# Will this change to a Trainium2 kernel pass its check?

The kernel runs 3 model parts in a row (stable3, qwenmoe, mobilellm) on the 8 cores of one Trainium2 chip. It is written with Tile and Bass and kept as a source tree under src/, which a build step joins into one file. The check builds it, runs it in the instruction-level simulator with the race detector on, and compares the outputs with a reference. The source before the change passes.

## The change

~~~diff
--- a/src/common/consts.py
+++ b/src/common/consts.py
@@ -12,20 +12,26 @@
     return t == OWN * (core // 2) + i
 class Consts:
     def __init__(self, k, extra):
+        self.k, self.at = k, {}
         named = tables() | extra
         data = np.concatenate([named[n] for n in named], axis=1).astype(ml_dtypes.bfloat16)
         table = k.nc.inline_tensor(data, name="ones_and_zeros")
-        tile, self.ones = k.buf("consts"), k.buf("ones")
-        k.nc.scalar.dma_start(tile[:], table[:, :])
-        k.nc.vector.memset(self.ones[:], 1.0)
-        k.nc.vector.memset(k.buf("one")[:], 1.0)
-        k.nc.vector.memset(k.buf("eps")[:], EPS)
+        k.nc.scalar.dma_start(k.buf("consts")[:], table[:, :])
+        for name, value in (("ones", 1.0), ("one", 1.0), ("eps", EPS)):
+            k.nc.vector.memset(k.buf(name)[:], value)
         at = 0
         for n in named:
-            width = named[n].shape[1]
-            setattr(self, n, tile[:, at : at + width])
-            at += width
+            self.at[n] = (at, at + named[n].shape[1])
+            at += named[n].shape[1]
         rows = k.nc.inline_tensor(picks().astype(ml_dtypes.bfloat16), name="row_picks")
-        self.pick_pair = k.buf("picks")[:]
-        k.nc.gpsimd.dma_start(self.pick_pair, rows[k.ds(k.pid, 1), :, :].rearrange("o t i -> (o t) i"))
+        k.nc.gpsimd.dma_start(k.buf("picks")[:], rows[k.ds(k.pid, 1), :, :].rearrange("o t i -> (o t) i"))
+    def __getattr__(self, name):
+        lo, hi = self.at[name]
+        return self.k.buf("consts")[:, lo:hi]
+    @property
+    def ones(self):
+        return self.k.buf("ones")
+    @property
+    def pick_pair(self):
+        return self.k.buf("picks")[:]
 
--- a/src/common/kernel.py
+++ b/src/common/kernel.py
@@ -1,20 +1,25 @@
 import concourse.bass as bass
 from src.common.arena import BANK
+from src.common.types import LANES
 class Kernel:
     def __init__(self, tc, ins, outs, arena):
         self.tc, self.nc, self.ins, self.outs, self.arena = tc, tc.nc, ins, outs, arena
-        self.sbuf = self.psum = self.const = self.stream = None
+        self.sbuf = self.psum = self.const = self.stream = self.pid = None
         self.tiles, self.turn = {}, 0
+        self.touched = self.section = None
+        self.lanes = {lane: tc.alloc_semaphore(f"lane_{lane}") for lane in LANES}
         self.ds = bass.ds
+    def touch(self, tile):
+        if self.touched is not None:
+            self.touched[id(tile)] = tile
+        return tile
     def buf(self, name):
         if name not in self.tiles:
             shape, dtype, _, _ = self.arena.want[name]
             self.tiles[name] = self.sbuf.tile(list(shape), dtype, name=name, offset=self.arena.at[name])
-        return self.tiles[name]
-    def sbuf_const(self, name, shape, dtype):
-        return self.buf(name)
+        return self.touch(self.tiles[name])
     def bank(self, name, shape, dtype, bank):
-        return self.psum.tile(list(shape), dtype, name=name, offset=bank * BANK)
+        return self.touch(self.psum.tile(list(shape), dtype, name=name, offset=bank * BANK))
     def evac(self, out, in_, engine=None):
         self.turn += 1
         if (engine or ("dve", "act")[self.turn % 2]) == "dve":
--- /dev/null
+++ b/src/common/section.py
@@ -0,0 +1,31 @@
+from src.common.types import LANES
+class Section:
+    def __init__(self, k, name):
+        self.k, self.name = k, name
+        self.counts, self.seen, self.done, self.freed = {}, {}, {}, set()
+    def __enter__(self):
+        self.k.touched, self.k.section = {}, self
+        self.block = self.k.tc.tile_critical(name=self.name, done=self.done)
+        self.block.__enter__()
+        return self
+    def mark(self, lane, inst):
+        inst.then_inc(self.k.lanes[lane], 1)
+        self.counts[lane] = self.counts.get(lane, 0) + 1
+        return lane, self.counts[lane]
+    def wait(self, lane, *marks):
+        for other, n in marks:
+            if self.seen.get((lane, other), 0) < n:
+                getattr(self.k.nc, LANES[lane]).wait_ge(self.k.lanes[other], n)
+                self.seen[lane, other] = n
+    def free(self, tile, *marks):
+        self.freed.add(id(tile))
+        for lane, n in marks:
+            self.done.setdefault((self.k.lanes[lane], n), []).append(tile)
+    def __exit__(self, *error):
+        if not error[0]:
+            for lane, n in self.counts.items():
+                rest = [tile for tile in self.k.touched.values() if id(tile) not in self.freed]
+                self.done.setdefault((self.k.lanes[lane], n), []).extend(rest)
+        self.k.touched = self.k.section = None
+        return self.block.__exit__(*error)
+
--- a/src/common/stream.py
+++ b/src/common/stream.py
@@ -17,14 +17,14 @@
     def tile(self, one):
         at = self.place(per_partition(one.shape, one.dtype))
         return self.k.sbuf.tile(list(one.shape), one.dtype, name=one.name, offset=at)
-    def load(self, loads, window=IN_FLIGHT):
+    def load(self, loads):
         for one in loads:
             tile = self.tiles[one.name] = self.tile(one)
-            sem = self.sems[self.count % window]
+            sem = self.sems[self.count % IN_FLIGHT]
             self.count += 1
             with self.k.tc.tile_critical(name=f"load_{one.name}", done={(sem, 16 * len(one.pieces)): [tile]}):
                 for view, src in one.pieces:
                     self.k.nc.sync.dma_start(view(tile), src).then_inc(sem, 16)
     def __getitem__(self, name):
-        return self.tiles[name]
+        return self.k.touch(self.tiles[name])
 
--- a/src/common/types.py
+++ b/src/common/types.py
@@ -7,5 +7,6 @@
 ENGINE = mybir.EngineType
 CORES = 8
 EVERY_CORE = [list(range(CORES))]
+LANES = {"pe": "tensor", "act": "scalar", "dve": "vector", "pool": "gpsimd"}
 SIZE = {BF16: 2, F32: 4}
 
--- a/src/qwenmoe/config.py
+++ b/src/qwenmoe/config.py
@@ -5,7 +5,7 @@
 BLOCKS = EXPERTS + 1
 K = WIDTH // 128
 STEP = 16
-LOADS = (4, 4, 2, 1)
+LOADS = (2, 2, 2, 2)
 PARTS = [(0, 112), (112, 112), (224, 128)]
 CHUNKS = [(x, part) for x in range(BLOCKS) for part in range(len(PARTS))]
 PASS_ON = 1152
--- a/src/schedule.py
+++ b/src/schedule.py
@@ -71,7 +71,7 @@
         s_down.run(k)
         s_hand.scatter(k, parts)
         rows = Spread(k, k.buf("q_y0")[:])
-        load(q_plan.gate_up(k, 0) + q_plan.gate_up(k, 1), window=2)
+        load(q_plan.gate_up(k, 0) + q_plan.gate_up(k, 1))
         s_hand.spread(k, rows)
         parts = Spread(k, k.buf("q_recv")[:])
         m_enter.rotation(k)
--- a/src/stable3/down.py
+++ b/src/stable3/down.py
@@ -1,12 +1,19 @@
+from src.common.section import Section
 from src.common.types import F32
 from src.stable3.config import BANK, BANKS, CHUNKS, TOKENS
 def run(k):
-    hidT, part = k.buf("s_hidT"), k.buf("s_part")
-    banks = [k.bank(f"s_down_ps{n}", (TOKENS, BANK), F32, 3 + n) for n in range(BANKS)]
-    for c, (_, rows) in enumerate(CHUNKS):
-        w = k.stream[f"s_down{c}"]
+    with Section(k, "s_down") as s:
+        hidT, part = k.buf("s_hidT"), k.buf("s_part")
+        banks = [k.bank(f"s_down_ps{n}", (TOKENS, BANK), F32, 3 + n) for n in range(BANKS)]
+        ready = []
+        for c, (_, rows) in enumerate(CHUNKS):
+            w, last = k.stream[f"s_down{c}"], c == len(CHUNKS) - 1
+            for n, ps in enumerate(banks):
+                mm = k.nc.tensor.matmul(ps[:], hidT[0:rows, c, :], w[:, n * BANK : (n + 1) * BANK], start=c == 0, stop=last)
+                ready += [s.mark("pe", mm)] if last or n == BANKS - 1 else []
+            s.free(w, ready[-1])
         for n, ps in enumerate(banks):
-            k.nc.tensor.matmul(ps[:], hidT[0:rows, c, :], w[:, n * BANK : (n + 1) * BANK], start=c == 0, stop=c == len(CHUNKS) - 1)
-    for n, ps in enumerate(banks):
-        k.evac(part[:, n * BANK : (n + 1) * BANK], ps[:])
+            lane = ("dve", "act")[n % 2]
+            s.wait(lane, ready[n - BANKS])
+            s.mark(lane, k.evac(part[:, n * BANK : (n + 1) * BANK], ps[:], lane))
 
--- a/src/stable3/gate_up.py
+++ b/src/stable3/gate_up.py
@@ -1,22 +1,29 @@
+from src.common.section import Section
 from src.common.types import ACT, F32
 from src.stable3.config import CHUNKS, K, STEP, TOKENS
 PER_BANK = 5
+PARTS = ((0, PER_BANK), (PER_BANK, len(CHUNKS)))
 def run(k):
-    hT = k.buf("s_hT")
-    ps = {}
-    for i, name in enumerate(("gate", "up")):
-        for b in range(2):
-            ps[name, b] = k.bank(f"s_{name}_ps{b}", (128, PER_BANK, TOKENS), F32, 2 * i + b)
-    for j in range(K):
-        for name in ("gate", "up"):
-            w = k.stream[f"s_{name}{j // STEP}"]
-            for c, (at, _) in enumerate(CHUNKS):
-                out = ps[name, c // PER_BANK][:, c % PER_BANK, :]
-                first, last = c % PER_BANK == 0, c in (PER_BANK - 1, len(CHUNKS) - 1)
-                k.nc.tensor.matmul(out, w[:, j % STEP, at : at + 128], hT[:, j, :], start=first and j == 0, stop=last and j == K - 1)
-    sg, hidT = k.buf("s_sg"), k.buf("s_hidT")
-    for b, (lo, hi) in enumerate(((0, PER_BANK), (PER_BANK, len(CHUNKS)))):
-        n = hi - lo
-        k.nc.scalar.activation(sg[:, lo:hi, :], ps["gate", b][:, 0:n, :], ACT.Silu)
-        k.nc.vector.tensor_mul(hidT[:, lo:hi, :], ps["up", b][:, 0:n, :], sg[:, lo:hi, :])
+    with Section(k, "s_gate_up") as s:
+        hT, sg, hidT = k.buf("s_hT"), k.buf("s_sg"), k.buf("s_hidT")
+        ps = {}
+        for i, name in enumerate(("gate", "up")):
+            for b in range(2):
+                ps[name, b] = k.bank(f"s_{name}_ps{b}", (128, PER_BANK, TOKENS), F32, 2 * i + b)
+        for j in range(K):
+            for name in ("gate", "up"):
+                w = k.stream[f"s_{name}{j // STEP}"]
+                for c, (at, _) in enumerate(CHUNKS):
+                    first, last = c % PER_BANK == 0, c in (PER_BANK - 1, len(CHUNKS) - 1)
+                    out = ps[name, c // PER_BANK][:, c % PER_BANK, :]
+                    mm = k.nc.tensor.matmul(out, w[:, j % STEP, at : at + 128], hT[:, j, :], start=first and j == 0, stop=last and j == K - 1)
+                if j % STEP == STEP - 1:
+                    read = s.mark("pe", mm)
+                    s.free(w, read)
+        s.wait("act", read)
+        s.wait("dve", read)
+        for b, (lo, hi) in enumerate(PARTS):
+            silu = s.mark("act", k.nc.scalar.activation(sg[:, lo:hi, :], ps["gate", b][:, 0 : hi - lo, :], ACT.Silu))
+            s.wait("dve", silu)
+            s.mark("dve", k.nc.vector.tensor_mul(hidT[:, lo:hi, :], ps["up", b][:, 0 : hi - lo, :], sg[:, lo:hi, :]))
 
~~~

## Review

The diff removes the window argument of Stream.load and takes every semaphore from the ring by IN_FLIGHT, and it makes __getitem__ call touch. Starting from that hunk: how does src/common/stream.py place the tiles, how many semaphores does the ring hold, and on what does each load complete?

~~~text
$ cat -n src/common/stream.py | sed -n '1,40p'
1	from src.common.arena import per_partition
2	IN_FLIGHT = 8
3	class Load:
4	    def __init__(self, name, shape, dtype, pieces):
5	        self.name, self.shape, self.dtype, self.pieces = name, shape, dtype, pieces
6	class Stream:
7	    def __init__(self, k, base, size):
8	        self.k, self.base, self.end, self.at = k, base, base + size, base
9	        self.tiles, self.count = {}, 0
10	        self.sems = [k.tc.alloc_semaphore(f"stream{i}") for i in range(IN_FLIGHT)]
11	    def place(self, size):
12	        size = -(-size // 32) * 32
13	        if self.at + size > self.end:
14	            self.at = self.base
15	        at, self.at = self.at, self.at + size
16	        return at
17	    def tile(self, one):
18	        at = self.place(per_partition(one.shape, one.dtype))
19	        return self.k.sbuf.tile(list(one.shape), one.dtype, name=one.name, offset=at)
20	    def load(self, loads, window=IN_FLIGHT):
21	        for one in loads:
22	            tile = self.tiles[one.name] = self.tile(one)
23	            sem = self.sems[self.count % window]
24	            self.count += 1
25	            with self.k.tc.tile_critical(name=f"load_{one.name}", done={(sem, 16 * len(one.pieces)): [tile]}):
26	                for view, src in one.pieces:
27	                    self.k.nc.sync.dma_start(view(tile), src).then_inc(sem, 16)
28	    def __getitem__(self, name):
29	        return self.tiles[name]
~~~

Lines 2-27 show a ring: place wraps to base at line 14, eight semaphores exist, and each load completes on one semaphore at 16 per piece. They do not show what waits. The diff drops window=2 in src/schedule.py. Which loads stand before and after that call, and which readers lie between them?

~~~text
$ cat -n src/schedule.py | sed -n '1,80p'
1	import src.mobilellm.cache as m_cache
2	import src.mobilellm.config as m_config
3	import src.mobilellm.enter as m_enter
4	import src.mobilellm.finish as m_finish
5	import src.mobilellm.mix as m_mix
6	import src.mobilellm.mlp as m_mlp
7	import src.mobilellm.out_proj as m_out
8	import src.mobilellm.plan as m_plan
9	import src.mobilellm.qkv as m_qkv
10	import src.mobilellm.scores as m_scores
11	import src.mobilellm.tables as m_tables
12	import src.qwenmoe.down as q_down
13	import src.qwenmoe.enter as q_enter
14	import src.qwenmoe.gate_up as q_gate_up
15	import src.qwenmoe.hand_over as q_hand
16	import src.qwenmoe.norm as q_norm
17	import src.qwenmoe.plan as q_plan
18	import src.stable3.down as s_down
19	import src.stable3.gate_up as s_gate_up
20	import src.stable3.hand_over as s_hand
21	import src.stable3.norm as s_norm
22	import src.stable3.plan as s_plan
23	from src.common.arena import Arena
24	from src.common.consts import Consts
25	from src.common.exchange import Spread
26	from src.common import gains, norms
27	from src.common.kernel import Kernel
28	from src.common.stream import Stream
29	from src.common.to_first import Gather
30	from src.common.types import ACT, BF16, ENGINE, F32
31	STAGES = ["start", "s_norm", "s_gate_up", "s_down", "s_hand", "q_norm", "q_gate_up", "q_down", "q_hand", "m_qkv", "m_scores", "m_mix", "m_out", "m_mlp", "m_finish", "end"]
32	RING = 136 * 1024
33	LIMIT = 207 * 1024
34	ORDERED = {ENGINE.PE, ENGINE.Activation, ENGINE.DVE, ENGINE.Pool, ENGINE.SP}
35	def plan():
36	    a = Arena(STAGES, RING, LIMIT)
37	    a.add("consts", (128, 128 + 12 + 512 + 12 + 256), BF16, "start", "end")
38	    a.add("picks", (96, 12), BF16, "start", "end")
39	    a.add("one", (128, 1), F32, "start", "end")
40	    a.add("eps", (128, 1), F32, "start", "end")
41	    gains.buffers(a)
42	    a.add("gains", (128, gains.COLUMNS), F32, "s_norm", "end")
43	    a.add("ones", (128, 128), BF16, "start", "end")
44	    s_plan.buffers(a)
45	    q_plan.buffers(a)
46	    m_plan.buffers(a)
47	    a.solve()
48	    return a
49	def run(tc, ins, outs):
50	    k = Kernel(tc, ins, outs, plan())
51	    with tc.tile_pool(name="sbuf", bufs=1) as k.sbuf, tc.psum_pool(name="psum", bufs=1) as k.psum, tc.manual_schedule(engines=ORDERED):
52	        k.stream = Stream(k, 0, RING)
53	        load = k.stream.load
54	        s_norm.load(k)
55	        k.pid = k.nc.gpsimd.partition_id()
56	        gains.load(k)
57	        k.const = Consts(k, m_tables.tables())
58	        load(s_plan.gate_up(k))
59	        q_enter.load(k)
60	        s_hand.load(k)
61	        m_enter.load(k)
62	        parts = Spread(k, k.buf("s_recv")[0:96, :])
63	        norms.use_roots(k)
64	        s_norm.run(k)
65	        gains.run(k)
66	        s_norm.transpose(k)
67	        q_enter.gates(k)
68	        s_gate_up.run(k)
69	        norms.use_roots(k)
70	        load(s_plan.down(k))
71	        s_down.run(k)
72	        s_hand.scatter(k, parts)
73	        rows = Spread(k, k.buf("q_y0")[:])
74	        load(q_plan.gate_up(k, 0) + q_plan.gate_up(k, 1), window=2)
75	        s_hand.spread(k, rows)
76	        parts = Spread(k, k.buf("q_recv")[:])
77	        m_enter.rotation(k)
78	        q_norm.run(k)
79	        q_gate_up.run(k, 0)
80	        q_gate_up.run(k, 1)
~~~

Line 74 loads Qwen gate_up sets 0 and 1 after s_down.run, and lines 79-80 read them; line 70 loads down after s_gate_up.run. The diff also turns LOADS into (2, 2, 2, 2). From q_plan at line 17: how does src/qwenmoe/plan.py cut pieces from LOADS, and do they still cover every K column?

~~~text
$ cat -n src/qwenmoe/plan.py | sed -n '1,55p'
1	from src.common.stream import Load
2	from src.common.types import BF16, F32
3	from src.qwenmoe.config import BLOCK, CHUNKS, EXPERTS, K, LOADS, OWN, PARTS, PASS_ON, STEP, TOKENS, WIDTH
4	def buffers(a):
5	    a.add("q_gates16", (TOKENS, EXPERTS), BF16, "start", "s_gate_up")
6	    a.add("q_gates", (128, EXPERTS, TOKENS), F32, "s_norm", "q_gate_up")
7	    a.add("q_y0", (TOKENS, 2560), BF16, "s_hand", "end")
8	    a.add("q_c", (TOKENS, WIDTH), BF16, "q_norm", "q_norm")
9	    a.add("q_sq", (TOKENS, WIDTH), BF16, "q_norm", "q_norm")
10	    a.add("q_stat", (TOKENS, 4), F32, "q_norm", "q_norm")
11	    a.add("q_xT", (128, K, TOKENS), BF16, "q_norm", "q_gate_up")
12	    a.add("q_sg", (128, 2, len(PARTS), TOKENS), F32, "q_gate_up", "q_gate_up")
13	    a.add("q_up", (128, 2, len(PARTS), TOKENS), F32, "q_gate_up", "q_gate_up")
14	    a.add("q_hidT", (128, len(CHUNKS), TOKENS), BF16, "q_gate_up", "m_out")
15	    a.add("q_twice", (128, len(CHUNKS), TOKENS), BF16, "q_gate_up", "q_down")
16	    a.add("q_part", (TOKENS, PASS_ON), BF16, "q_down", "q_hand")
17	    a.add("q_recv", (TOKENS, PASS_ON), BF16, "start", "q_hand")
18	    a.add("q_rest", (TOKENS, WIDTH), BF16, "q_hand", "m_finish")
19	    a.add("q_recv2", (TOKENS, WIDTH), BF16, "m_out", "m_finish")
20	    a.add("q_own", (OWN, WIDTH), BF16, "m_out", "end")
21	    a.add("q_y1", (TOKENS, WIDTH), BF16, "q_hand", "end")
22	def gate_up(k, x):
23	    out, n = [], K // LOADS[x]
24	    for name, shared in (("gate", "w_sg"), ("up", "w_su")):
25	        w = k.ins[f"qwenmoe_w_{name}"][x, :, :] if x < EXPERTS else k.ins[f"qwenmoe_{shared}"][:, :]
26	        w = w.rearrange("(p r) f -> p r f", r=STEP)
27	        for s in range(LOADS[x]):
28	            out.append(Load(f"q_{name}{x}_{s}", (128, n, BLOCK), BF16, [(lambda t: t[:], w[:, s * n : (s + 1) * n, :])]))
29	    return out
30	def down(k, name, lo, hi):
31	    out = []
32	    for x, part in CHUNKS:
33	        first, n = PARTS[part]
34	        src = k.ins["qwenmoe_w_down"][x, :, lo:hi] if x < EXPERTS else k.ins["qwenmoe_w_sd"][:, lo:hi]
35	        out.append(Load(f"q_{name}{x}_{part}", (n, hi - lo), BF16, [(lambda t: t[:], src[first : first + n, :])]))
36	    return out
~~~

The same hunk in src/qwenmoe/config.py sets LOADS beside K, STEP and BLOCKS. Which files use LOADS or STEP, and what are the widths behind K?

~~~text
$ grep -rnE 'LOADS|STEP\b|^WIDTH|^K =|^EXPERTS|^BLOCKS|^TOKENS|^CHUNKS|^BANKS?\b|^PARTS|k\.stream\[|window|sbuf_const|stream = ' src
src/qwenmoe/down.py:7:    return k.stream["q_{}{}_{}".format(name, *CHUNKS[c])]
src/qwenmoe/norm.py:6:from src.qwenmoe.config import K, STEP, TOKENS, WIDTH
src/qwenmoe/norm.py:26:            to_columns(k, ps[:, i, :], c[:, rows.columns(first + i, STEP)], TOKENS)
src/qwenmoe/config.py:1:TOKENS = 96
src/qwenmoe/config.py:2:WIDTH = 2048
src/qwenmoe/config.py:3:EXPERTS = 3
src/qwenmoe/config.py:5:BLOCKS = EXPERTS + 1
src/qwenmoe/config.py:6:K = WIDTH // 128
src/qwenmoe/config.py:7:STEP = 16
src/qwenmoe/config.py:8:LOADS = (4, 4, 2, 1)
src/qwenmoe/config.py:9:PARTS = [(0, 112), (112, 112), (224, 128)]
src/qwenmoe/config.py:10:CHUNKS = [(x, part) for x in range(BLOCKS) for part in range(len(PARTS))]
src/qwenmoe/config.py:12:BANK = 384
src/qwenmoe/hand_over.py:4:BANK = 512
src/qwenmoe/plan.py:3:from src.qwenmoe.config import BLOCK, CHUNKS, EXPERTS, K, LOADS, OWN, PARTS, PASS_ON, STEP, TOKENS, WIDTH
src/qwenmoe/plan.py:23:    out, n = [], K // LOADS[x]
src/qwenmoe/plan.py:26:        w = w.rearrange("(p r) f -> p r f", r=STEP)
src/qwenmoe/plan.py:27:        for s in range(LOADS[x]):
src/qwenmoe/gate_up.py:2:from src.qwenmoe.config import EXPERTS, K, LOADS, PARTS, TOKENS
src/qwenmoe/gate_up.py:9:            w, row = k.stream[f"q_{name}{x}_{j * LOADS[x] // K}"], j % (K // LOADS[x])
src/stable3/down.py:7:        w = k.stream[f"s_down{c}"]
src/stable3/norm.py:6:from src.stable3.config import K, STEP, TOKENS, WIDTH
src/stable3/norm.py:8:PARTS = 5
src/stable3/norm.py:30:            to_columns(k, ps[:, i, :], c[:, rows.columns(first + i, STEP)], TOKENS)
src/stable3/config.py:1:TOKENS = 96
src/stable3/config.py:2:WIDTH = 2560
src/stable3/config.py:4:K = WIDTH // 128
src/stable3/config.py:5:STEP = 5
src/stable3/config.py:6:CHUNKS = [(0, 128), (128, 128), (256, 128), (384, 128), (512, 112), (624, 112), (736, 128)]
src/stable3/config.py:8:BANK = 512
src/stable3/config.py:9:BANKS = WIDTH // BANK
src/stable3/plan.py:3:from src.stable3.config import CHUNKS, HIDDEN, K, OWN, STEP, TOKENS, WIDTH
src/stable3/plan.py:17:    out, step = [], 128 * STEP
src/stable3/plan.py:18:    for s in range(K // STEP):
src/stable3/plan.py:20:            src = k.ins[f"stable3_w_{name}"][s * step : (s + 1) * step, :].rearrange("(p r) f -> p r f", r=STEP)
src/stable3/plan.py:21:            out.append(Load(f"s_{name}{s}", (128, STEP, HIDDEN), BF16, [(lambda t: t[:], src)]))
src/stable3/gate_up.py:2:from src.stable3.config import CHUNKS, K, STEP, TOKENS
src/stable3/gate_up.py:12:            w = k.stream[f"s_{name}{j // STEP}"]
src/stable3/gate_up.py:16:                k.nc.tensor.matmul(out, w[:, j % STEP, at : at + 128], hT[:, j, :], start=first and j == 0, stop=last and j == K - 1)
src/mobilellm/mix.py:16:    raw, v, pT, pnT, mix, mixT = k.stream["m_vraw"], k.buf("m_v"), k.buf("m_pT"), k.buf("m_pnT"), k.buf("m_mix"), k.buf("m_mixT")
(74 lines in all)
~~~

The grep showed LOADS used in src/qwenmoe/plan.py:23-28 and src/qwenmoe/gate_up.py:9; with K 16 both give eight rows a tile, so the pieces cover K. stable3 has STEP 5 and K 20. Section hands Tile an empty done dict filled later and reuses lane semaphores: where does lib define tile_critical and its done handling?

~~~text
$ grep -rnE 'tile_critical|done\b.*(dict|sem|items|threshold)|_critical\b.*def|def .*critical|def manual_schedule' lib/concourse
(library or docs, not printed)
~~~

The grep pointed to the tile_critical declaration at lib/concourse/tile_rust.pyi:849, its done parameter at 854, and wait_critical_data_deps at 847. What does that declaration say of when done is read, of reaching thresholds and clearing between sections, and of waiting for tiles the body touches, on which engines?

~~~text
$ cat -n lib/concourse/tile_rust.pyi | sed -n '840,918p'
(library or docs, not printed)
~~~

The declaration gives only types: done maps a semaphore and a value to a list, and says nothing of reading time, clearing or waits. Which docs lines state how the thresholds of tile_critical with done release tiles, and how its semaphores restart?

~~~text
$ grep -rnE 'done=|done\[|`done`|tile_critical.*(clear|wait|semaphore|zero|slot)' docs
(library or docs, not printed)
~~~

The grep pointed to docs/trainium-docs/programming-models/02-tile.md:135-160: values count from a section's entry, sections may share a semaphore, and a tile under several keys needs all of them. Does that section also say how readiness is waited for at entry, and what waits inside a body need?

~~~text
$ cat -n docs/trainium-docs/programming-models/02-tile.md | sed -n '116,176p'
(library or docs, not printed)
~~~

Lines 147-161 show done read at section close, counts taken from entry, Tile waiting for inputs, and increments waiting on earlier counts; so lanes restart safely. Open: the ring at stream.py:13-14, where new LOADS may shift wraps over unread tiles; evac's return; q_gate_up order. From src/schedule.py:80, which loads follow, and behind which readers?

~~~text
$ cat -n src/schedule.py | sed -n '79,130p'
79	        q_gate_up.run(k, 0)
80	        q_gate_up.run(k, 1)
81	        for x in (2, 3):
82	            load(q_plan.gate_up(k, x))
83	            q_gate_up.run(k, x)
84	        load(q_plan.down(k, "down", 0, 1152))
85	        s_hand.store(k, k.buf("q_y0"))
86	        norms.use_roots(k)
87	        q_down.first(k)
88	        load(m_plan.cache(k, "k"))
89	        load(m_plan.qk(k))
90	        q_hand.send(k, parts)
91	        halves = Spread(k, k.buf("m_zs")[:])
92	        m_enter.clear(k)
93	        load(m_plan.cache(k, "v"))
94	        load(m_plan.v(k))
95	        load(m_plan.out(k))
96	        q_down.Rest(k, 0).step()
97	        for b in range(m_cache.BATCHES):
98	            m_cache.run(k, b)
99	        q_down.Rest(k, 1).step()
100	        m_qkv.norm(k, q_hand.hand_over(k, m_config.STEP))
101	        m_qkv.products(k)
102	        m_qkv.rotate(k)
103	        m_scores.run(k)
104	        third = q_down.Rest(k, 2)
105	        m_mix.transpose(k)
106	        m_qkv.values(k)
107	        k.nc.scalar.preload_act_table(ACT.Silu)
108	        m_mix.run(k)
109	        load(m_plan.mlp(k, ("gate", "up")))
110	        load(q_plan.down(k, "late", 1152, 2048))
111	        load(m_plan.mlp(k, ("down",)))
112	        m_out.run(k, halves)
113	        rest = Spread(k, k.buf("q_recv2")[:], stream="rows")
114	        third.step()
115	        q_down.Rest(k, 3).step()
116	        q_down.Rest(k, 4).step()
117	        q_hand.scatter_rows(k, rest)
118	        last = Gather(k, k.buf("m_parts")[:])
119	        m_mlp.norm(k)
120	        m_mlp.products(k)
121	        m_mlp.down(k)
122	        m_finish.send(k, last)
123	        rest = Gather(k, k.buf("q_y1")[:], stream="rows")
124	        q_hand.rows(k)
125	        q_hand.send_rows(k, rest)
126	        m_finish.run(k)
127	        q_hand.store(k)
~~~

Lines 81-83 run each later set after its load, and 84-127 list the rest; ring offsets still need widths. Hazards held open: wraps, a removed sbuf_const or window user, evac returning nothing to mark, other users of stream semaphores. Which src lines use sbuf_const, window, sems or tile_critical, set HIDDEN and BLOCK, or return evac's instruction?

~~~text
$ grep -rnE 'sbuf_const|window=|stream\.load|\bsems\[|HIDDEN =|BLOCK =|return self\.nc|self\.nc\.(scalar|vector)|tile_critical|Load\(f?"s_down|const\.(k|at)\b|def tables|"s_(sg|hidT|hT|part)",' src
src/qwenmoe/config.py:4:BLOCK = 352
src/stable3/config.py:3:HIDDEN = 864
src/stable3/plan.py:10:    a.add("s_hT", (128, K, TOKENS), BF16, "s_norm", "s_gate_up")
src/stable3/plan.py:11:    a.add("s_sg", (128, len(CHUNKS), TOKENS), F32, "s_gate_up", "s_gate_up")
src/stable3/plan.py:12:    a.add("s_hidT", (128, len(CHUNKS), TOKENS), BF16, "s_gate_up", "s_down")
src/stable3/plan.py:13:    a.add("s_part", (TOKENS, WIDTH), BF16, "s_down", "s_hand")
src/stable3/plan.py:27:        out.append(Load(f"s_down{c}", (n, WIDTH), BF16, [(lambda t: t[:], src)]))
src/mobilellm/config.py:12:HIDDEN = 384
src/mobilellm/tables.py:3:def tables():
src/schedule.py:53:        load = k.stream.load
src/schedule.py:74:        load(q_plan.gate_up(k, 0) + q_plan.gate_up(k, 1), window=2)
src/common/stream.py:20:    def load(self, loads, window=IN_FLIGHT):
src/common/stream.py:23:            sem = self.sems[self.count % window]
src/common/stream.py:25:            with self.k.tc.tile_critical(name=f"load_{one.name}", done={(sem, 16 * len(one.pieces)): [tile]}):
src/common/consts.py:6:def tables():
src/common/kernel.py:14:    def sbuf_const(self, name, shape, dtype):
src/common/kernel.py:21:            return self.nc.vector.tensor_copy(out, in_)
src/common/kernel.py:22:        return self.nc.scalar.copy(out, in_)
~~~

evac returns its instruction (kernel.py:21-22); sbuf_const and window have no other src user; stream.py:23 alone indexes sems. stable3's HIDDEN is 864 and qwenmoe's BLOCK 352. The stable3 gate_up and down run functions call buf and bank inside the Section's critical body, unlike stream.py:22-25, which places before entry. What do the docs say of allocating a pool tile inside a section?

~~~text
$ grep -rnE '(critical|section|body).{0,160}(alloc|\.tile\(|offset=|slot|release)|(alloc|\.tile\(|offset=|slot|release).{0,160}(critical section|tile_critical|a section|the body)' docs/trainium-docs/programming-models/02-tile.md
(library or docs, not printed)
~~~

No line printed from that docs file forbids a pool tile placed inside a section, so that point stays open, likely allowed. The earlier grep pointed to src/qwenmoe/gate_up.py:9 as the only indexer of gate and up tiles by LOADS. Does its loop pick the right tile and row for n of 8, for sets 2 and 3 too?

~~~text
$ cat -n src/qwenmoe/gate_up.py | sed -n '1,40p'
1	from src.common.types import ACT, F32
2	from src.qwenmoe.config import EXPERTS, K, LOADS, PARTS, TOKENS
3	def run(k, x):
4	    nc, xT = k.nc, k.buf("q_xT")
5	    ps, n = {}, len(PARTS)
6	    for i, name in enumerate(("gate", "up")):
7	        ps[name] = k.bank(f"q_{name}_ps{x}", (128, n, TOKENS), F32, 2 * (x % 2) + i)
8	        for j in range(K):
9	            w, row = k.stream[f"q_{name}{x}_{j * LOADS[x] // K}"], j % (K // LOADS[x])
10	            for c, (at, _) in enumerate(PARTS):
11	                nc.tensor.matmul(ps[name][:, c, :], w[:, row, at : at + 128], xT[:, j, :], start=j + c == 0, stop=j + c == K + n - 2)
12	    sg, up = k.buf("q_sg")[:, x % 2, :, :], k.buf("q_up")[:, x % 2, :, :]
13	    hidT, twice = (k.buf(name)[:, x * n : (x + 1) * n, :] for name in ("q_hidT", "q_twice"))
14	    nc.scalar.activation(sg, ps["gate"][:], ACT.Silu)
15	    if x < EXPERTS:
16	        nc.vector.tensor_mul(up, ps["up"][:], k.buf("q_gates")[:, x : x + 1, :].to_broadcast([128, n, TOKENS]))
17	        nc.vector.tensor_mul(hidT, up, sg)
18	    else:
19	        nc.vector.tensor_mul(hidT, ps["up"][:], sg)
20	    for half in range(2):
21	        to = twice.rearrange("p c (g h i) -> p c g h i", g=4, h=2)[:, :, :, half, :]
22	        nc.gpsimd.tensor_copy(to, hidT[:, :, 0:48].rearrange("p c (g i) -> p c g i", g=4))
~~~

The row loop answers yes: gate_up.py:9 takes tile j*2//16 and row j%8, matching plan.py:28 for all four sets. Ring, lane counts, evac and semaphores close on printed lines; placing tiles inside a section body stays open, likely harmless. Does the changed kernel build, run without a race and match the reference?

## Verdict

1. The change puts stable3 gate_up and down into Sections with explicit marks, cuts each Qwen gate and up matrix into two loads, and drops window=2.
2. Before, Tile ordered the matmuls, evacuations and reuse. Now act and dve wait on pe, dve waits on each Silu, and each evacuation waits for its bank's last matmul. kernel.py:21-22 return the instruction to mark.
3. Lane counts restart in s_down. For a listed semaphore, 02-tile.md:147 and 157 count values from entry, shift the body's own wait_ge and hold this core's increments for the previous section's count; done is read at close. Closed.
4. Ring, the weightiest risk: 8*8640 + 7*5120 + 4*5632 = 127488 of 139264. Set 1 fits two tiles of 5632 to 138752, then wraps; the old four of 2816 ended at the same byte. Sets 1, 2 and 3 then end at 11264, 33792 and 56320 as before. Those bytes held s_gate and s_up weights, read at schedule.py:68 before line 74, and freed at their last matmul's mark. Closed.
5. qwenmoe/gate_up.py:9 and plan.py:23-28 agree on tile and row. Closed.
6. Stream semaphores: stream.py:23 is the indexer; an increment waits for an earlier load on the same SP queue, so no cycle arises. Closed.
7. Open: buf and bank place tiles inside the body; no printed line forbids it, so refusal is unlikely.

Forecast: passes.

## The check

~~~text
tile_stack_stable3_qwenmoe_mobilellm.py: 41 modules, 1082 lines
Relative error of output 0 in the simulator: 3.004e-03
Relative error of output 1 in the simulator: 4.586e-03
Relative error of output 2 in the simulator: 5.940e-03
1 passed
~~~

## What the pass rests on

The check passed, so the tiles placed inside these two section bodies are accepted. The candidate is src/stable3/down.py's wait on each bank's last matmul before evacuation. Which lib lines define RaceCondition?

~~~text
$ grep -rnE 'RaceCondition|(accumulat|psum).{0,80}(unfinished|pending|before.{0,20}stop|open group)|(pending|unfinished).{0,60}(accumulat|psum)' lib/concourse
(library or docs, not printed)
~~~

Which docs lines say how the race detector decides that two accesses are unordered, and what the simulator does with a PSUM read during an accumulation group?

~~~text
$ grep -rnE '[Rr]ace detector|RaceCondition|detect_race|accumulation group' docs
(library or docs, not printed)
~~~

In the changed src/stable3/down.py, which line carries the evacuation's wait, and what do ready's entries hold for the first chunk and for the last chunk?

~~~text
$ cat -n src/stable3/down.py | sed -n '1,19p'
1	from src.common.section import Section
2	from src.common.types import F32
3	from src.stable3.config import BANK, BANKS, CHUNKS, TOKENS
4	def run(k):
5	    with Section(k, "s_down") as s:
6	        hidT, part = k.buf("s_hidT"), k.buf("s_part")
7	        banks = [k.bank(f"s_down_ps{n}", (TOKENS, BANK), F32, 3 + n) for n in range(BANKS)]
8	        ready = []
9	        for c, (_, rows) in enumerate(CHUNKS):
10	            w, last = k.stream[f"s_down{c}"], c == len(CHUNKS) - 1
11	            for n, ps in enumerate(banks):
12	                mm = k.nc.tensor.matmul(ps[:], hidT[0:rows, c, :], w[:, n * BANK : (n + 1) * BANK], start=c == 0, stop=last)
13	                ready += [s.mark("pe", mm)] if last or n == BANKS - 1 else []
14	            s.free(w, ready[-1])
15	        for n, ps in enumerate(banks):
16	            lane = ("dve", "act")[n % 2]
17	            s.wait(lane, ready[n - BANKS])
18	            s.mark(lane, k.evac(part[:, n * BANK : (n + 1) * BANK], ps[:], lane))
~~~

down.py:17 gives each evacuation its bank's own mark; race_detector.pyi:44 makes PsumBankConflict a RaceCondition. The docs grep pointed to docs/trainium-docs/memories/02-psum.md:169 on the group check and 206 on the bank rule. Does the group check also object to a read of an open group, ahead of the race detector?

~~~text
$ cat -n docs/trainium-docs/memories/02-psum.md | sed -n '164,208p'
(library or docs, not printed)
~~~

02-psum.md:169 has a read from a group not yet closed raise in the simulator, but does not say which check comes first; by line 206, accesses of two engines to the same bank and quadrant with no order between them are a PsumBankConflict. Taking away the wait at down.py:17 whole lets DVE reach bank 3 straight after its own gate_up work. Does the simulator stop on that first read, before any matmul of s_down has written?

Line 17 of src/stable3/down.py makes each evacuation wait for the last matmul of its own bank; inside a Section body Tile does not order the body's matmuls against its evacuations, so this wait alone there keeps the copy behind those matmuls. Without it DVE can copy s_down_ps0 while PE still needs hidT from the s_gate_up multiplies. The copy should then read bank 3 bytes last written through s_up_ps1, which is a bad read.

~~~diff
--- a/src/stable3/down.py
+++ b/src/stable3/down.py
@@ -14,6 +14,5 @@
             s.free(w, ready[-1])
         for n, ps in enumerate(banks):
             lane = ("dve", "act")[n % 2]
-            s.wait(lane, ready[n - BANKS])
             s.mark(lane, k.evac(part[:, n * BANK : (n + 1) * BANK], ps[:], lane))
 
~~~

Bad read: the build should succeed, then the simulator should stop at an evacuation in src/stable3/down.py with a potentially conflicting or uninitialized PSUM read, likely of s_down_ps0 by DVE, before PE has written that bank.

~~~text
tile_stack_stable3_qwenmoe_mobilellm.py: 41 modules, 1081 lines
E   concourse.bass_interp.WorkerRaceCondition: Worker process crashed during simulation: 1 (exit code 1), 2 (exit code 1), 3 (exit code 1), 4 (exit code 1), 5 (exit code 1), 6 (exit code 1), 7 (exit code 1), 8 (exit code 1)
E   Worker 1 raised bass_rust.PsumBankConflict: PSUM bank conflict (core 0): DVE READ(s_down_ps0_628) and the earlier PE WRITE(s_down_ps0_628) both use PSUM bank 3, partitions 0-31, and nothing orders them: the earlier instruction is PE instruction #391 and engine DVE is only synchronized with PE instructions through #390. Two engines may not access one 2048-byte PSUM bank within the same 32-partition quadrant at the same time, reads included and whether or not their bytes overlap (here partitions 0-95 on PE and 0-95 on DVE): the bank is one single-ported RAM per partition and the hardware does not arbitrate. On trn2 the NEFF runs to completion and NRT reports TRAINIUM_NC_ERROR_TYPE_PSUM_COLLISION (NRT_EXEC_COMPLETED_WITH_ERR, code 1004), a colliding read can return corrupted data and a colliding Activation or DVE write is mostly dropped; measured for every pairing of a PE write, an Activation read or write and a DVE read or write in one block, clean across quadrants and across banks. Order the two with a semaphore wait, or put them on different banks. (neuron-cc's scheduler fences s
E   Prior Instruction I-633 :  PE Matmult wait:S[DMAHW1_88]>=16 out=[dt.float32@s_down_ps0_628_set:[[512, 96], [1, 512]]] in=[dt.bfloat16@s_down0_590_set:[[2560, 128], [1, 512]], dt.bfloat16@s_hidT_286_set:[[672, 128], [1, 96]]] start_tensor_calc=True stop_tensor_calc=False tile_size=(128, 128) tile_position=(0, 0)  layer=timed_kernel
E   Current Instruction I-668 : DVE TensorCopy wait:S[Activation_88]>=11 out=[dt.bfloat16@s_part_627_set:[[2560, 96], [1, 512]]] in=[dt.float32@s_down_ps0_628_set:[[512, 96], [1, 512]]]  update:S[lane_dve]++1 layer=timed_kernel
E   Prior WRITE AP: PhysicalAccessPattern(ap=[[512, 96], [1, 512]], offset=0, dtype=dt.float32, dynamic_ap_info=None, memref='s_down_ps0_628', memsetref='s_down_ps0_628_set', shape_register=None, bass_ap=None)
E   Current READ AP: PhysicalAccessPattern(ap=[[512, 96], [1, 512]], offset=0, dtype=dt.float32, dynamic_ap_info=None, memref='s_down_ps0_628', memsetref='s_down_ps0_628_set', shape_register=None, bass_ap=None)
E   Prior Instruction Traceback:
E     File "test_sim_stack_stable3_qwenmoe_mobilellm.py", line 1161, in test_tile_stack_stable3_qwenmoe_mobilellm
E       _rtest()
E     File "test_sim_stack_stable3_qwenmoe_mobilellm.py", line 867, in test_tile_stack_stable3_qwenmoe_mobilellm
E       _ret = tile_stack_stable3_qwenmoe_mobilellm_kernel(tc, ins, outs)
E     File "src/main.py:27, in tile_stack_stable3_qwenmoe_mobilellm_kernel
E       schedule__run(tc, ins, outs)
E     File "src/schedule.py:71, in schedule__run
E       stable3_down__run(k)
E     File "src/stable3/down.py:12, in stable3_down__run
E       mm = k.nc.tensor.matmul(ps[:], hidT[0:rows, c, :], w[:, n * stable3_config__BANK : (n + 1) * stable3_config__BANK], start=c == 0, stop=last)
E   Current Instruction Traceback:
E     File "test_sim_stack_stable3_qwenmoe_mobilellm.py", line 1161, in test_tile_stack_stable3_qwenmoe_mobilellm
E       _rtest()
E     File "test_sim_stack_stable3_qwenmoe_mobilellm.py", line 867, in test_tile_stack_stable3_qwenmoe_mobilellm
E       _ret = tile_stack_stable3_qwenmoe_mobilellm_kernel(tc, ins, outs)
E     File "src/main.py:27, in tile_stack_stable3_qwenmoe_mobilellm_kernel
E       schedule__run(tc, ins, outs)
E     File "src/schedule.py:71, in schedule__run
E       stable3_down__run(k)
E     File "src/stable3/down.py:17, in stable3_down__run
E       s.mark(lane, k.evac(part[:, n * stable3_config__BANK : (n + 1) * stable3_config__BANK], ps[:], lane))
E     File "src/common/kernel.py:26, in evac
E       return self.nc.vector.tensor_copy(out, in_)
E   (The other workers' errors are in this exception's `raised`, and on stderr.)
1 failed
~~~

## Why

In src/stable3/down.py, line 17 makes each copy wait, on the pe lane's semaphore, for the mark of its bank's last matmul. With that line alone removed, the run ended in PsumBankConflict on bank 3: DVE's read of s_down_ps0 was synchronized with PE only through #390, while #391, the first matmul into that tile, wrote it. The runs do not isolate the LOADS split, the ring placement, the dropped window=2 or the lane counts.

The verdict was right; the try slipped in taking the missing order to mean a read before PE had written. The message names the PE write as the earlier access.

In these runs the s_down copies held where each was ordered behind its bank's last matmul; without that order, the copy from bank 3 failed.

Read before the verdict: src/common/stream.py:1-40, src/schedule.py:1-80, src/qwenmoe/plan.py:1-55, lib/concourse/tile_rust.pyi:840-918, docs/trainium-docs/programming-models/02-tile.md:116-176, src/schedule.py:79-130, src/qwenmoe/gate_up.py:1-40.
